# Will this change to a Trainium2 kernel pass its check?

The kernel runs 3 model parts in a row (bertl, olmo1, exaone) on the 8 cores of one Trainium2 chip. It is written with Tile and Bass and kept as a source tree under src/, which a build step joins into one file. The check builds it, runs it in the instruction-level simulator with the race detector on, and compares the outputs with a reference. The source before the change passes.

## The change

~~~diff
--- a/src/bertl/config.py
+++ b/src/bertl/config.py
@@ -1,7 +1,8 @@
 NAMES = "x w_q b_q w_k b_k w_v b_v w_o b_o g_a b_a w_up b_up w_down b_down g_m b_m".split()
 VECTORS = "b_q b_k b_v b_o g_a b_a b_down g_m b_m b_up".split()
 BQ, BK, BV, BO, GA, BA, BD, GM, BM, BU = 0, 2, 4, 6, 14, 22, 30, 38, 46, 54
-VEC_ROWS = 86
+VEC_ROWS = 70
+OWN, PEER = 0, 1
 TOK = 96
 EPS = 0
 def tensors(k):
--- a/src/bertl/ffn.py
+++ b/src/bertl/ffn.py
@@ -1,51 +1,75 @@
 from src.bertl import plan
-from src.bertl.config import BD, BU, TOK
+from src.bertl.config import BD, BU, OWN, PEER, TOK
 from src.common import norms
-from src.common.banks import emptied, hold, keep_warm, work
+from src.common.banks import emptied, filled, hold, keep_warm, work
+from src.common.exchange import PAIR, to_peer
 from src.common.kit import ACT, ALU
 from src.common.stream import fetched, rows_view, slot
-def up(k):
-    for q in range(8):
+def up(k, who):
+    x = k.t[("h1", "h1_peer")[who]]
+    for q in range(4):
         w = rows_view(slot(k, plan.N_UP + q), 8, 512)
         fetched(k, k.pe, plan.N_UP + q)
         for a in range(2):
-            b, r = work(plan.W_UP + 2 * q + a)
+            b, r = work(plan.W_UP + 8 * who + 2 * q + a)
             k.pe.wait_ge(k.free[b], r)
             if q + a == 0:
-                keep_warm(k, b, 10)
-                k.pe.wait_ge(k.sem("b_h1"), 8)
+                start(k, who, b)
             for z in range(2):
                 i = 2 * a + z
                 for m in range(8):
-                    mm = k.pe.matmul(k.bank[b][:, z * TOK : z * TOK + TOK], w[:, m, i * 128 : i * 128 + 128], k.t["h1"][:, m, :], start=m == 0, stop=m == 7)
+                    mm = k.pe.matmul(k.bank[b][:, z * TOK : z * TOK + TOK], w[:, m, i * 128 : i * 128 + 128], x[:, m, :], start=m == 0, stop=m == 7)
             mm.then_inc(k.ready[b])
             k.act.wait_ge(k.ready[b], r + 1)
             for z in range(2):
                 i = 4 * q + 2 * a + z
-                op = k.act.activation(k.t["hid"][:, i, :], k.bank[b][:, z * TOK : z * TOK + TOK], ACT.Gelu_apprx_tanh, bias=k.t["b_vec"][:, BU + i : BU + i + 1])
+                op = k.act.activation(k.t["hid"][:, who, i, :], k.bank[b][:, z * TOK : z * TOK + TOK], ACT.Gelu_apprx_tanh, bias=k.t["b_vec"][:, BU + i : BU + i + 1])
             op.then_inc(k.free[b])
-def down(k):
-    banks = [hold(plan.L_DOWN + z) for z in range(2)]
-    for b, r in banks:
+def start(k, who, b):
+    if who == PEER:
+        k.pe.wait_ge(k.sem("r_b_h1"), PAIR)
+        return
+    keep_warm(k, b, 10)
+    k.pe.wait_ge(k.sem("b_h1"), 8)
+    k.pool.wait_ge(k.sem("b_h1"), 8)
+    to_peer(k, k.t["h1_peer"][:].rearrange("p m c -> p (m c)"), k.t["h1"][:].rearrange("p m c -> p (m c)"), "r_b_h1")
+def down(k, who):
+    uses = [plan.L_DOWN + 2 * (who == OWN) + z for z in range(2)]
+    for u in uses:
+        b, r = hold(u)
         k.pe.wait_ge(k.free[b], r)
-    for q in range(8):
+    for q in range(4):
         w = rows_view(slot(k, plan.N_DOWN + q), 4, 1024)
         fetched(k, k.pe, plan.N_DOWN + q)
         for a in range(2):
-            b, r = work(plan.W_UP + 2 * q + a)
-            k.pe.wait_ge(k.free[b], r + 1)
+            k.pe.wait_ge(*emptied(k, work, plan.W_UP + 8 * who + 2 * q + a))
         for i in range(4):
             for m in range(8):
-                out = k.bank[banks[m // 4][0]][:, m % 4 * TOK : m % 4 * TOK + TOK]
-                mm = k.pe.matmul(out, w[:, i, m * 128 : m * 128 + 128], k.t["hid"][:, 4 * q + i, :], start=q + i + m % 4 == 0,
-                                 stop=q == 7 and i == 3 and m % 4 == 3, skip_group_check=True)
-                if q == 7 and i == 3 and m % 4 == 3:
-                    mm.then_inc(k.ready[banks[m // 4][0]])
-        if q < 7:
+                b, r = hold(uses[m // 4])
+                mm = k.pe.matmul(k.bank[b][:, m % 4 * TOK : m % 4 * TOK + TOK], w[:, i, m * 128 : m * 128 + 128], k.t["hid"][:, who, 4 * q + i, :],
+                                 start=q + i + m % 4 == 0, stop=q == 3 and i == 3 and m % 4 == 3, skip_group_check=True)
+                if q == 3 and i == 3 and m % 4 == 3:
+                    mm.then_inc(k.ready[b])
+        if q < 3 and who == OWN:
             mm.then_inc(k.sem("b_down_read"))
+    (send_part if who == PEER else residual)(k, uses)
+def send_part(k, uses):
+    for z, u in enumerate(uses):
+        b, r = hold(u)
+        engine = (k.act, k.dve)[z]
+        engine.wait_ge(*filled(k, hold, u))
+        dst, src = k.t["y_part"][:, 4 * z : 4 * z + 4, :], k.bank[b][:, : 4 * TOK].rearrange("p (m c) -> p m c", m=4)
+        copy = k.act.copy(dst, src) if z == 0 else k.dve.tensor_copy(dst, src)
+        copy.then_inc(k.free[b])
+        k.pool.wait_ge(*emptied(k, hold, u))
+    to_peer(k, k.t["y_peer"][:].rearrange("p m c -> p (m c)"), k.t["y_part"][:].rearrange("p m c -> p (m c)"), "r_b_y")
     k.dve.wait_ge(k.sem("b_x1n"), 8)
+    k.dve.wait_ge(k.sem("r_b_y"), PAIR)
+    k.dve.tensor_tensor(k.t["x1n"][:], k.t["x1n"][:], k.t["y_peer"][:], ALU.add).then_inc(k.sem("b_x1n"))
+def residual(k, uses):
+    k.dve.wait_ge(k.sem("b_x1n"), 9)
     for m in range(8):
-        b, r = banks[m // 4]
+        b, r = hold(uses[m // 4])
         if m % 4 == 0:
             k.dve.wait_ge(k.ready[b], r + 1)
         op = k.dve.scalar_tensor_tensor(k.t["y"][:, m, :], k.bank[b][:, m % 4 * TOK : m % 4 * TOK + TOK], k.t["b_vec"][:, BD + m : BD + m + 1],
@@ -53,6 +77,6 @@
         op.then_inc(k.free[b] if m % 4 == 3 else k.sem("b_y"))
         if m % 4 == 3:
             k.dve.wait_ge(k.sem("b_y"), m - m // 4)
-            k.dve.wait_ge(*emptied(k, hold, plan.L_DOWN + m // 4))
+            k.dve.wait_ge(*emptied(k, hold, uses[m // 4]))
             norms.add_tiles(k, k.t["y"][:, m - 3 : m + 1, :], k.t["fsum"][:, m // 4, :])
 
--- a/src/bertl/loads.py
+++ b/src/bertl/loads.py
@@ -13,10 +13,10 @@
     out.append(Load([(v[:64], src[:64]), (v[64:], src[64:])], filled(k, work, plan.W_QKV + 6)))
     for i in range(2):
         out.append(block(k, plan.N_O + i, w["w_o"][i * 512 : i * 512 + 512, :], 4, 1024, filled(k, work, plan.W_OUT + 7)))
-    for q in range(8):
-        out.append(block(k, plan.N_UP + q, w["w_up"][:, q * 512 : q * 512 + 512], 8, 512, filled(k, work, plan.W_UP + 2 * q + 1)))
-    for q in range(8):
-        read = (k.sem("b_down_read"), q + 1) if q < 7 else filled(k, hold, plan.L_DOWN + 1)
+    for q in range(4):
+        out.append(block(k, plan.N_UP + q, w["w_up"][:, q * 512 : q * 512 + 512], 8, 512, filled(k, work, plan.W_UP + 8 + 2 * q + 1)))
+    for q in range(4):
+        read = (k.sem("b_down_read"), q + 1) if q < 3 else filled(k, hold, plan.L_DOWN + 3)
         out.append(block(k, plan.N_DOWN + q, w["w_down"][q * 512 : q * 512 + 512, :], 4, 1024, read))
     return out
 def fetch_block_rows(k, pid):
--- a/src/bertl/plan.py
+++ b/src/bertl/plan.py
@@ -14,8 +14,8 @@
 L_MIX = 0
 L_NORM_A = L_MIX + 2
 L_DOWN = L_NORM_A + 2
-L_NORM_M = L_DOWN + 2
+L_NORM_M = L_DOWN + 4
 L_END = L_NORM_M + 2
-N_QK, N_V, N_O, N_UP, N_DOWN = 0, 1, 2, 4, 12
-N_END = N_DOWN + 8
+N_QK, N_V, N_O, N_UP, N_DOWN = 0, 1, 2, 4, 8
+N_END = N_DOWN + 4
 
--- a/src/common/arena.py
+++ b/src/common/arena.py
@@ -9,8 +9,8 @@
     "ones_f": (1248, [128, 128], F32),
     "ones_h": (1760, [128, 2, 128], BF),
     "eps": (2272, [128, 2], F32),
-    "b_vec": (2304, [128, 86], F32),
-    "b_raw": (2656, [86, 128], BF),
+    "b_vec": (2304, [128, 70], F32),
+    "b_raw": (2656, [70, 128], BF),
     "scaled_bq": (2912, [128, 2], F32),
     "y0": (3072, [128, 8, 96], BF),
     "y0_rows": (4608, [96, 1024], BF),
@@ -42,7 +42,10 @@
     "rstd": (38560, [128, 2, 96], F32),
     "h1": (39328, [128, 8, 96], BF),
     "x1n": (40864, [128, 8, 96], F32),
-    "hid": (43936, [128, 32, 96], BF),
+    "hid": (43936, [128, 2, 16, 96], BF),
+    "h1_peer": (10752, [128, 8, 96], BF),
+    "y_peer": (12288, [128, 8, 96], F32),
+    "y_part": (68608, [128, 8, 96], F32),
     "y": (50080, [128, 8, 96], F32),
 }
 OLMO1 = {
@@ -63,8 +66,12 @@
     "trig_raw": (58112, [128, 2, 4, 2, 64], BF),
     "fsum": (60416, [128, 2, 96], F32),
     "stat2": (50688, [128, 3, 8], F32),
-    "part_o": (61440, [128, 2, 2048], BF),
-    "recv_o": (39936, [128, 2, 2048], BF),
+    "part_o0": (16384, [128, 2048], BF),
+    "part_o1": (69632, [128, 2048], BF),
+    "recv_o0": (39936, [128, 2048], BF),
+    "recv_o1": (44032, [128, 2048], BF),
+    "recv_o2": (61440, [128, 2048], BF),
+    "recv_o3": (65536, [128, 2048], BF),
     "ht": (0, [128, 2, 8, 16, 32], BF),
     "hid2": (16384, [128, 8, 256], BF),
     "gate": (20480, [128, 2, 256], F32),
--- a/src/common/exchange.py
+++ b/src/common/exchange.py
@@ -14,6 +14,13 @@
             k.pool.remote_dma(place(arm.logical % CORES), src, remote_sem=k.sem(arrival), local_sem=k.sem("rows_sent"), pid=peer.peer_pid,
                               routing_id=peer.peer_routing_id, dma_engine_mask=peer.peer_dma_mask)
             k.pool.sem_inc(k.sem(arrival), AT_RANK0)
+PAIR = 16
+def to_peer(k, out, src, arrival):
+    for arm in k.pool.switch_core_id(n=128):
+        peer = get_cc_xor_peer_info(arm.logical, 1)
+        assert peer.peer_dma_mask.bit_count() == PAIR
+        k.pool.remote_dma(out, src, remote_sem=k.sem(arrival), local_sem=k.sem("pair_sent"), pid=peer.peer_pid, routing_id=peer.peer_routing_id,
+                          dma_engine_mask=peer.peer_dma_mask)
 def rows_sent(k, sends):
     for arm in k.pool.switch_core_id(n=128):
         peer = route(arm.logical)
--- a/src/common/shards.py
+++ b/src/common/shards.py
@@ -2,6 +2,7 @@
 QUAD = ("core_b", "hbm")
 SPEC = {
     "bertl_w_q": (None, QUAD), "bertl_w_k": (None, QUAD), "bertl_w_v": (None, QUAD),
+    "bertl_w_up": (None, "hbm"), "bertl_b_up": ("hbm",), "bertl_w_down": ("hbm", None),
     "bertl_b_q": (QUAD,), "bertl_b_k": (QUAD,), "bertl_b_v": (QUAD,),
     "olmo1_w_q": (None, ALL), "olmo1_w_k": (None, ALL), "olmo1_w_v": (None, ALL), "olmo1_w_o": (ALL, None),
     "olmo1_w_gate": (None, ALL), "olmo1_w_up": (None, ALL), "olmo1_w_down": (ALL, None),
--- a/src/exaone/keys.py
+++ b/src/exaone/keys.py
@@ -15,9 +15,8 @@
     last.then_inc(k.ready[b])
     engine = (k.act, k.dve)[j % 2]
     engine.wait_ge(k.ready[b], r + 1)
-    if j < 4:
-        for t in (2, 3):
-            engine.wait_ge(k.sem(f"o_mid_sent{t}"), 16)
+    if j in (4, 5):
+        engine.wait_ge(k.sem("o_mid_sent3"), 16)
     dst = k.t["kt"][:, j, :]
     copy = k.act.copy(dst, out) if j % 2 == 0 else k.dve.tensor_copy(dst, out)
     copy.then_inc(k.free[b])
--- a/src/exaone/loads.py
+++ b/src/exaone/loads.py
@@ -14,7 +14,7 @@
         out.append(Load([(v[:, :4], src[:, :4]), (v[:, 4:], src[:, 4:])], release[z]))
     return out
 def keys(k):
-    return cache(k, before.N_KEYS, tensors(k)["k_past"], [filled(k, turn, base("keys", j, ring=1)) for j in (3, 7)])
+    return cache(k, before.N_KEYS, tensors(k)["k_past"], [filled(k, turn, base("keys", j, ring=1)) for j in (3, 5)])
 def weight_loads(k):
     w = tensors(k)
     out = [block(k, plan.N_Q, w["w_q"], 16, 256, None)]
--- a/src/olmo1/oproj.py
+++ b/src/olmo1/oproj.py
@@ -1,5 +1,5 @@
-from src.common.banks import emptied, filled, hold, work
-from src.common.exchange import ARRIVED, CREDIT, give_credit, scatter
+from src.common.banks import emptied, hold, work
+from src.common.exchange import ARRIVED, scatter
 from src.common.kit import ALU
 from src.common.stream import fetched, rows_view, slot
 from src.olmo1 import plan
@@ -19,7 +19,7 @@
     engine.wait_ge(k.ready[b], r + 1)
     if t >= 2 and n < 2:
         engine.wait_ge(k.sem(f"o_mid_sent{t - 2}"), 16)
-    dst = k.t["part_o"][:, t % 2, n * 512 : n * 512 + 512]
+    dst = k.t[f"part_o{t % 2}"][:, n * 512 : n * 512 + 512]
     copy = k.act.copy(dst, k.bank[b]) if n % 2 == 0 else k.dve.tensor_copy(dst, k.bank[b])
     copy.then_inc(k.free[b])
     if n == 3:
@@ -27,21 +27,16 @@
 def send(k, t):
     for n in range(4):
         k.pool.wait_ge(*emptied(k, work, base("op", t, n)))
-    if t >= 2:
-        k.pool.wait_ge(k.sem(f"r_o_mid_credit{t - 2}"), CREDIT)
-    scatter(k, k.t["recv_o"][:, t % 2, :], k.t["part_o"][:, t % 2, :], f"r_o_mid{t}", "R (S c) f -> S (R c) f", sent=f"o_mid_sent{t}")
+    scatter(k, k.t[f"recv_o{t}"][:], k.t[f"part_o{t % 2}"][:], f"r_o_mid{t}", "R (S c) f -> S (R c) f", sent=f"o_mid_sent{t}")
 def add_up(k, t):
     b, r = work(base("sum", t))
     k.pe.wait_ge(k.sem(f"r_o_mid{t}"), ARRIVED)
     k.pe.wait_ge(k.free[b], r)
     for m in range(16):
-        mm = k.pe.matmul(k.bank[b][:, m * 16 : m * 16 + 16], k.t["recv_o"][:, t % 2, m * 128 : m * 128 + 128], k.tab["sum16"], start=True, stop=True)
+        mm = k.pe.matmul(k.bank[b][:, m * 16 : m * 16 + 16], k.t[f"recv_o{t}"][:, m * 128 : m * 128 + 128], k.tab["sum16"], start=True, stop=True)
     mm.then_inc(k.ready[b])
     k.dve.wait_ge(k.ready[b], r + 1)
     ps = k.bank[b][:, :256].rearrange("p (z m c) -> p z m c", z=2, m=8)
     res = k.t["y0"][:, :, 32 + t * 16 : 48 + t * 16].unsqueeze(1).to_broadcast([128, 2, 8, 16])
     k.dve.tensor_tensor(k.t["x2"][:, :, t * 16 : t * 16 + 16].rearrange("p (z m) c -> p z m c", z=2), ps, res, ALU.add).then_inc(k.free[b])
-    if t < 2:
-        k.pool.wait_ge(*filled(k, work, base("sum", t)))
-        give_credit(k, f"r_o_mid_credit{t}")
 
--- a/src/order.py
+++ b/src/order.py
@@ -10,8 +10,8 @@
     return out + [("mix", 1, 0), ("mix", 1, 1)]
 def ops(t):
     return [("op", t, n) for n in range(4)]
-MIDDLE = attention() + ops(2)[:3] + [("sum", 0)] + ops(2)[3:] + ops(3)[:3] + [("sum", 1)] + ops(3)[3:] + [("mean", 0), ("keys", 4), ("keys", 5), ("scale", 0)]
-MIDDLE += [("sum", 2), ("keys", 6), ("sum", 3), ("mean", 1), ("keys", 7), ("scale", 1)] + [("keys", j) for j in range(4)]
+MIDDLE = attention() + ops(2) + ops(3) + [("sum", 0), ("sum", 1), ("mean", 0), ("keys", 6), ("keys", 7), ("scale", 0)]
+MIDDLE += [("sum", 2), ("keys", 4), ("sum", 3), ("mean", 1), ("keys", 5), ("scale", 1)] + [("keys", j) for j in range(4)]
 G = [[(z, 1, i) for z in ("gate", "up")] for i in range(8)]
 D = [[("down", t, n) for n in range(4)] for t in range(4)]
 LAST = [(z, 0, i) for i in range(8) for z in ("gate", "up")] + D[0] + D[1] + [("red", 0), ("hand_over",)] + G[0] + [("rows", 0)]
--- a/src/schedule.py
+++ b/src/schedule.py
@@ -9,6 +9,7 @@
 from src.bertl import qkv as b_qkv
 from src.bertl import rows as b_rows
 from src.bertl import turn_x as b_turn_x
+from src.bertl.config import OWN, PEER, VEC_ROWS
 from src.bertl.config import VECTORS as B_VECTORS
 from src.bertl.config import tensors as b_tensors
 from src.common import arena, banks, constants, stream
@@ -78,16 +79,14 @@
     b_loads.fetch_own_rows(k, pid)
     stream.issue(k, loads, 2, 10)
     k.sp.wait_ge(k.sem("r_b_mix"), ARRIVED)
-    stream.issue(k, loads, 10, 23)
-    k.sp.wait_ge(k.sem("r_o_n"), ARRIVED)
-    stream.issue(k, loads, 23, 32)
+    stream.issue(k, loads, 10, 26)
     k.sp.wait_ge(k.sem("r_o_h1"), ARRIVED)
-    stream.issue(k, loads, 32, len(loads))
+    stream.issue(k, loads, 26, len(loads))
 def bertl(k):
     constants.make(k)
     b_turn_x.block_positions(k)
     b_qkv.project_qk(k)
-    constants.to_columns(k, k.t["b_raw"], k.t["b_vec"], 86, "b_vec_in", 160, b_plan.T_VEC)
+    constants.to_columns(k, k.t["b_raw"], k.t["b_vec"], VEC_ROWS, "b_vec_in", 160, b_plan.T_VEC)
     b_qkv.project_v(k)
     b_qkv.copy_out(k)
     b_turn_x.own_positions(k)
@@ -99,8 +98,10 @@
     b_oproj.run(k)
     b_norm_a.run(k)
     o_fold.diagonals(k)
-    b_ffn.up(k)
-    b_ffn.down(k)
+    for who in (OWN, PEER):
+        b_ffn.up(k, who)
+    for who in (PEER, OWN):
+        b_ffn.down(k, who)
     b_norm_m.run(k)
 def olmo1(k):
     o_handoff.run(k)
@@ -117,10 +118,11 @@
 STEPS |= {"d3": e_out.ffn_part, "fin": e_out.sum_ffn, "fin_norm": e_final.run, "fin_rows": e_final.rows}
 def end(k):
     k.pool.wait_ge(k.sem("sent"), SENT + 16 * 3)
-    k.pool.wait_ge(k.sem("credits_out"), 64)
+    k.pool.wait_ge(k.sem("credits_out"), 32)
     for t in range(4):
         k.pool.wait_ge(k.sem(f"o_mid_sent{t}"), 16)
         k.pool.wait_ge(k.sem(f"o_sent{t}"), 16)
+    k.pool.wait_ge(k.sem("pair_sent"), 32)
     rows_sent(k, 5)
     k.pool.sem_inc(k.sem("end"), 1)
 
~~~

## Review

The diff adds or splits several tiles in src/common/arena.py: h1_peer at 10752, y_peer at 12288, y_part at 68608, part_o0 at 16384, part_o1 at 69632 and recv_o0 to recv_o3. Which tiles of the unchanged file lie on those byte ranges?

~~~text
$ cat -n src/common/arena.py | sed -n '1,80p'
1	from src.common.kit import BF, F32
2	SLOTS, SLOT = 15, 8192
3	CONST, RING = 0, 11264
4	WORK = RING + SLOTS * SLOT
5	END = WORK + 78592
6	SIZE = {BF: 2, F32: 4}
7	CONSTANTS = {
8	    "tab": (0, [128, 612], BF),
9	    "ones_f": (1248, [128, 128], F32),
10	    "ones_h": (1760, [128, 2, 128], BF),
11	    "eps": (2272, [128, 2], F32),
12	    "b_vec": (2304, [128, 86], F32),
13	    "b_raw": (2656, [86, 128], BF),
14	    "scaled_bq": (2912, [128, 2], F32),
15	    "y0": (3072, [128, 8, 96], BF),
16	    "y0_rows": (4608, [96, 1024], BF),
17	    "trig": (6656, [128, 2, 512], BF),
18	    "o_vec": (8704, [128, 32], F32),
19	    "e_vec": (8832, [128, 32], F32),
20	    "e_gain": (8960, [128, 2], F32),
21	    "turn": (8992, [128, 3, 128], F32),
22	    "mean64": (10528, [128, 128], F32),
23	    "hid3": (11040, [128, 4, 16], BF),
24	    "one_col": (11168, [128, 1], F32),
25	}
26	BERTL = {
27	    "tab_f": (0, [128, 612], F32),
28	    "xb": (2560, [128, 3, 1024], BF),
29	    "xo": (8704, [96, 1024], BF),
30	    "xt": (10752, [128, 8, 384], BF),
31	    "xot": (16896, [128, 8, 96], BF),
32	    "q": (18432, [128, 2, 384], BF),
33	    "k": (19968, [128, 2, 384], BF),
34	    "v": (21504, [128, 3, 256], BF),
35	    "p": (23040, [128, 4, 384], BF),
36	    "pt": (26112, [128, 2, 3, 384], BF),
37	    "stat": (30720, [128, 3, 12], F32),
38	    "mix": (30880, [128, 8, 2, 3, 16], BF),
39	    "mixr": (32416, [128, 8, 96], BF),
40	    "x1": (33952, [128, 8, 96], F32),
41	    "sq": (37024, [128, 8, 96], BF),
42	    "rstd": (38560, [128, 2, 96], F32),
43	    "h1": (39328, [128, 8, 96], BF),
44	    "x1n": (40864, [128, 8, 96], F32),
45	    "hid": (43936, [128, 32, 96], BF),
46	    "y": (50080, [128, 8, 96], F32),
47	}
48	OLMO1 = {
49	    "nt": (0, [128, 8, 8, 64], BF),
50	    "nord": (8192, [128, 8, 512], BF),
51	    "ab": (16384, [128, 2, 2, 512], BF),
52	    "diag_g": (18432, [128, 16, 128], BF),
53	    "q2": (20480, [128, 2, 512], BF),
54	    "k2": (22528, [128, 2, 512], BF),
55	    "v2": (24576, [128, 4, 256], BF),
56	    "p2": (26624, [128, 4, 512], BF),
57	    "pt2": (30720, [128, 2, 1280], BF),
58	    "n0": (53248, [128, 8, 64], F32),
59	    "n0_sq": (55296, [128, 8, 64], BF),
60	    "nb": (56320, [128, 8, 64], BF),
61	    "root2": (50176, [128, 2, 64], F32),
62	    "o_raw": (57856, [32, 128], BF),
63	    "trig_raw": (58112, [128, 2, 4, 2, 64], BF),
64	    "fsum": (60416, [128, 2, 96], F32),
65	    "stat2": (50688, [128, 3, 8], F32),
66	    "part_o": (61440, [128, 2, 2048], BF),
67	    "recv_o": (39936, [128, 2, 2048], BF),
68	    "ht": (0, [128, 2, 8, 16, 32], BF),
69	    "hid2": (16384, [128, 8, 256], BF),
70	    "gate": (20480, [128, 2, 256], F32),
71	    "recv": (22528, [128, 2, 2048], BF),
72	    "part": (30720, [128, 2048], BF),
73	    "x2": (35840, [128, 16, 64], F32),
74	    "c2": (53248, [128, 2, 16, 32], F32),
75	    "sq2": (57344, [128, 2, 16, 32], BF),
76	    "hb": (59392, [128, 2, 16, 32], BF),
77	    "mix2": (48128, [128, 2, 512], BF),
78	    "y1t": (51200, [128, 4, 16, 16], BF),
79	    "rows0": (53248, [128, 2048], BF),
80	    "rows1": (57344, [128, 2048], BF),
~~~

In src/common/arena.py h1_peer and y_peer fall on xt (line 30) and nord (line 50), part_o0 falls on ab, diag_g and hid2 (lines 51, 52, 69), recv_o0 and recv_o1 fall on h1, x1n and hid. The table goes on past line 80: which further tiles lie on 16384 to 20480 and 39936 to 73728?

~~~text
$ cat -n src/common/arena.py | sed -n '81,150p'
81	    "rows2": (0, [128, 2048], BF),
82	    "rows3": (4096, [128, 2048], BF),
83	    "kt": (61440, [128, 8, 1024], BF),
84	    "ones_g": (77824, [128, 128], F32),
85	}
86	EXAONE = {
87	    "dup": (61440, [128, 2, 3, 128], F32),
88	    "cs_raw": (64512, [1, 2, 32], BF),
89	    "cs": (64640, [1, 2, 128], F32),
90	    "e_raw": (65664, [32, 128], BF),
91	    "gain_raw": (65920, [2, 2, 64], BF),
92	    "turn_sin": (66176, [128, 3, 128], F32),
93	    "x3e": (39936, [128, 8, 256], BF),
94	    "o3e": (44032, [128, 8, 256], BF),
95	    "qf": (48128, [128, 3, 16], F32),
96	    "qf_sq": (48320, [128, 48], F32),
97	    "root3": (48512, [128, 2, 48], F32),
98	    "qr": (48896, [128, 5, 16], BF),
99	    "qp": (49056, [128, 8, 4, 16], BF),
100	    "stat3": (50688, [64, 8], F32),
101	    "prod": (50816, [64, 4, 16], F32),
102	    "vn": (51072, [16, 64], BF),
103	    "d3e": (61440, [128, 8, 256], BF),
104	    "p3": (65536, [64, 1024], BF),
105	    "pt3": (67584, [128, 8, 64], BF),
106	    "diag": (68608, [64, 16, 64], F32),
107	    "mix3": (72704, [64, 64], F32),
108	    "mix3e": (72960, [64, 4, 64], BF),
109	    "mt3": (73472, [128, 2, 16], BF),
110	    "sq3": (73536, [128, 16, 16], F32),
111	    "part3": (74560, [128, 16], F32),
112	    "t3": (74624, [128, 16, 16], F32),
113	    "x31": (75648, [128, 16, 16], F32),
114	    "x31b": (76672, [128, 16, 16], BF),
115	    "o3m": (77184, [128, 256], BF),
116	    "d3m": (65536, [128, 256], BF),
117	    "y2": (66048, [128, 16, 16], BF),
118	    "y2_rows": (68608, [16, 2048], BF),
119	    "gate3": (78336, [128, 4, 16], F32),
120	    "one_row": (67712, [1, 128], F32),
121	}
122	def place(k):
123	    nc = k.nc
124	    base = (nc.sbuf_base + 31) // 32 * 32
125	    slab = nc.alloc_sbuf_tensor("slab", [128, END // 4], F32)
126	    areas = [(CONST, RING, CONSTANTS), (WORK, END, BERTL), (WORK, END, OLMO1), (WORK, END, EXAONE)]
127	    areas.append((RING, WORK, {f"slot{i}": (i * SLOT, [128, SLOT // 2], BF) for i in range(SLOTS)}))
128	    for start, end, plan in areas:
129	        for name, (at, shape, dtype) in plan.items():
130	            size = SIZE[dtype]
131	            for n in shape[1:]:
132	                size *= n
133	            assert start + at + size <= end, name
134	            k.t[name] = nc.alloc_sbuf_tensor_at(name, shape, dtype, offset=base + start + at)
~~~

src/common/arena.py lines 83 to 92 put kt over all of recv_o2, recv_o3 and part_o1, and dup, cs_raw, cs, e_raw, gain_raw and turn_sin over recv_o2 and recv_o3, while y_part meets recv_o3 and part_o1. The diff changes MIDDLE in src/order.py: what is the full order of steps, and which follow the part_o sends?

~~~text
$ cat -n src/order.py | sed -n '1,50p'
1	from src.olmo1 import plan
2	def attention():
3	    ops = [("op", t, n) for t in range(2) for n in range(4)]
4	    out = []
5	    for i in range(13):
6	        out += [("scores", i)] * (i < 8) + [("weigh", i - 1)] * (1 <= i < 9) + [("turned", i - 3)] * (3 <= i < 11)
7	        if i == 8:
8	            out += [("mix", 0, 0), ("mix", 0, 1)]
9	        out += ops[2 * (i - 9) : 2 * (i - 8)] if i > 8 else []
10	    return out + [("mix", 1, 0), ("mix", 1, 1)]
11	def ops(t):
12	    return [("op", t, n) for n in range(4)]
13	MIDDLE = attention() + ops(2)[:3] + [("sum", 0)] + ops(2)[3:] + ops(3)[:3] + [("sum", 1)] + ops(3)[3:] + [("mean", 0), ("keys", 4), ("keys", 5), ("scale", 0)]
14	MIDDLE += [("sum", 2), ("keys", 6), ("sum", 3), ("mean", 1), ("keys", 7), ("scale", 1)] + [("keys", j) for j in range(4)]
15	G = [[(z, 1, i) for z in ("gate", "up")] for i in range(8)]
16	D = [[("down", t, n) for n in range(4)] for t in range(4)]
17	LAST = [(z, 0, i) for i in range(8) for z in ("gate", "up")] + D[0] + D[1] + [("red", 0), ("hand_over",)] + G[0] + [("rows", 0)]
18	LAST += [("project",), G[1][0], ("head_norm",), G[1][1], ("rotate",), G[2][0], ("score",), G[2][1], ("red", 1), G[3][0], ("weights",), G[3][1], ("mix3",)]
19	LAST += [*G[4], ("rows", 1), ("mixed",), ("o3",), *G[5], *G[6], ("x31",), G[7][0], ("x31_norm",), G[7][1], *D[2][:2], ("gu3",), *D[2][2:], D[3][0], ("d3",)]
20	LAST += [*D[3][1:3], ("red", 2), D[3][3], ("fin",), ("rows", 2), ("fin_norm",), ("red", 3), ("rows", 3), ("fin_rows",)]
21	ORDER = MIDDLE + LAST
22	USES = {"scores": (1, 0, 0), "weigh": (0, 0, 0), "turned": (0, 1, 0), "mix": (0, 0, 1), "op": (1, 0, 0), "sum": (1, 0, 0), "mean": (0, 0, 1), "scale": (0, 0, 1)}
23	USES |= {"keys": (0, 1, 0), "gate": (1, 0, 0), "up": (0, 0, 0), "down": (1, 0, 0), "red": (1, 0, 0), "rows": (0, 2, 0), "hand_over": (0, 0, 0)}
24	USES |= {"project": (2, 0, 0), "head_norm": (1, 0, 0), "rotate": (1, 0, 0), "score": (1, 0, 2), "weights": (0, 1, 0), "mix3": (1, 0, 2), "mixed": (1, 0, 0)}
25	USES |= {"o3": (1, 0, 0), "x31": (1, 0, 0), "x31_norm": (1, 0, 0), "gu3": (1, 0, 0), "d3": (1, 0, 0), "fin": (1, 0, 0), "fin_norm": (1, 0, 0), "fin_rows": (0, 2, 0)}
26	BASE = {}
27	_at = (plan.W_END, plan.T_END, plan.L_END)
28	for _step in ORDER:
29	    BASE[_step] = _at
30	    _at = tuple(x + y for x, y in zip(_at, USES[_step[0]]))
31	def base(*step, ring=0):
32	    return BASE[step][ring]
~~~

The diff also changes src/schedule.py at its loads, its bertl function and its end: in which order do the engines receive the bertl, olmo1 and constant steps?

~~~text
$ cat -n src/schedule.py | sed -n '56,135p'
56	            nc.sync.dma_start(out=outs[0][:, :], in_=k.dram["y0"][:, :])
57	            for t in range(4):
58	                if t == 3:
59	                    nc.sync.dma_start(out=outs[2][:, :], in_=k.t["y2_rows"][:])
60	                nc.sync.dma_start(out=outs[1][t * 128 : t * 128 + 128, :], in_=rows[t][:])
61	def body(k, pid):
62	    constants.fetch(k)
63	    constants.fetch_rows(k, k.act, k.t["b_raw"], [b_tensors(k)[n] for n in B_VECTORS], "b_vec_in")
64	    k.pool.wait_ge(k.sem("full1"), 32)
65	    constants.fetch_rows(k, k.pool, k.t["o_raw"], [o_tensors(k)[n] for n in ("g_a", "g_m")], "o_vec_in")
66	    o_loads.fetch_small(k)
67	    e_loads.fetch_small(k)
68	    loads = b_loads.weight_loads(k) + o_loads.weight_loads(k, e_loads.keys(k)) + e_loads.weight_loads(k)
69	    stream_loads(k, loads, pid)
70	    bertl(k)
71	    olmo1(k)
72	    for step in ORDER:
73	        STEPS[step[0]](k, *step[1:])
74	    end(k)
75	def stream_loads(k, loads, pid):
76	    b_loads.fetch_block_rows(k, pid)
77	    stream.issue(k, loads, 0, 2)
78	    b_loads.fetch_own_rows(k, pid)
79	    stream.issue(k, loads, 2, 10)
80	    k.sp.wait_ge(k.sem("r_b_mix"), ARRIVED)
81	    stream.issue(k, loads, 10, 23)
82	    k.sp.wait_ge(k.sem("r_o_n"), ARRIVED)
83	    stream.issue(k, loads, 23, 32)
84	    k.sp.wait_ge(k.sem("r_o_h1"), ARRIVED)
85	    stream.issue(k, loads, 32, len(loads))
86	def bertl(k):
87	    constants.make(k)
88	    b_turn_x.block_positions(k)
89	    b_qkv.project_qk(k)
90	    constants.to_columns(k, k.t["b_raw"], k.t["b_vec"], 86, "b_vec_in", 160, b_plan.T_VEC)
91	    b_qkv.project_v(k)
92	    b_qkv.copy_out(k)
93	    b_turn_x.own_positions(k)
94	    b_attention.run(k)
95	    b_oproj.exchange(k)
96	    constants.to_columns(k, k.t["o_raw"], k.t["o_vec"], 32, "o_vec_in", 32, o_plan.T_VEC)
97	    o_trig.run(k)
98	    e_setup.run(k)
99	    b_oproj.run(k)
100	    b_norm_a.run(k)
101	    o_fold.diagonals(k)
102	    b_ffn.up(k)
103	    b_ffn.down(k)
104	    b_norm_m.run(k)
105	def olmo1(k):
106	    o_handoff.run(k)
107	    b_rows.run(k)
108	    o_fold.run(k)
109	    o_qkv.run(k)
110	    b_rows.send(k)
111	STEPS = {"scores": o_attention.scores, "weigh": o_attention.weigh, "turned": o_attention.turned, "mix": o_attention.mix, "op": o_oproj.run}
112	STEPS |= {"sum": o_oproj.add_up, "mean": o_norm_m.mean, "scale": o_norm_m.scale, "keys": e_keys.run}
113	STEPS |= {"gate": o_gate_up.gate, "up": o_gate_up.up, "down": o_down.run, "red": o_reduce.run, "rows": o_reduce.rows}
114	STEPS |= {"hand_over": e_query.hand_over, "project": e_query.project, "head_norm": e_query.head_norm, "rotate": e_query.rotate}
115	STEPS |= {"score": e_softmax.score, "weights": e_softmax.weights, "mix3": e_values.mix, "mixed": e_values.mixed}
116	STEPS |= {"o3": e_out.attention_part, "x31": e_out.sum_attention, "x31_norm": e_out.after_attention, "gu3": e_ffn.run}
117	STEPS |= {"d3": e_out.ffn_part, "fin": e_out.sum_ffn, "fin_norm": e_final.run, "fin_rows": e_final.rows}
118	def end(k):
119	    k.pool.wait_ge(k.sem("sent"), SENT + 16 * 3)
120	    k.pool.wait_ge(k.sem("credits_out"), 64)
121	    for t in range(4):
122	        k.pool.wait_ge(k.sem(f"o_mid_sent{t}"), 16)
123	        k.pool.wait_ge(k.sem(f"o_sent{t}"), 16)
124	    rows_sent(k, 5)
125	    k.pool.sem_inc(k.sem("end"), 1)
~~~

src/schedule.py line 98 runs e_setup in bertl before the MIDDLE steps of src/order.py lines 13 to 14, and gate and up follow them at line 17. Since part_o0 at 16384 shares bytes with hid2, ab and diag_g, which lines read or write hid2, ab, diag_g or nord, and which wait for o_mid_sent, pair_sent or credits_out?

~~~text
$ grep -rnE 'o_mid_sent|"hid2"|"ab"|"diag_g"|"nord"|"nt"|"xt"|"xot"|"y_part"|credits_out|give_credit|pair_sent|rows_sent|b_h1"|b_x1n"|b_down_read|filled\(k, hold, b?_?plan.L_DOWN|L_DOWN' src
src/olmo1/down.py:15:        mm = k.pe.matmul(k.bank[b], k.t["hid2"][:, kk, t % 2 * 128 : t % 2 * 128 + 128], w[:, kk % 2, n * 512 : n * 512 + 512], start=kk == 0, stop=kk == 7)
src/olmo1/reduce.py:2:from src.common.exchange import ARRIVED, give_credit, to_rank0
src/olmo1/reduce.py:17:        give_credit(k, f"r_o_credit{t}")
src/olmo1/handoff.py:21:    gather(k, k.t["nt"][:].rearrange("p s m c -> p s (m c)"), k.t["nb"][:].rearrange("p m c -> p (m c)"), "r_o_n", "R p f -> S p R f")
src/olmo1/fold.py:9:        k.dve.tensor_scalar(k.t["diag_g"][:, i, :], k.tab["ident"], k.t["o_vec"][:, GA + i : GA + i + 1], None, ALU.mult).then_inc(k.sem("o_diag"))
src/olmo1/fold.py:21:                k.pe.matmul(out, k.t["diag_g"][:, m, :], w[:, m, :], start=True, stop=False)
src/olmo1/fold.py:22:                mm = k.pe.matmul(out, k.t["diag_g"][:, 8 + m, :], w[:, 8 + m, :], start=False, stop=True)
src/olmo1/qkv.py:11:    nat = k.t["nt"][:].rearrange("p s m (t c) -> p m t s c", t=4)
src/olmo1/qkv.py:41:        op = k.dve.tensor_tensor(k.t["ab"][:, i % 2, z, :], k.bank[b][:], k.t["trig"][:, z, :], ALU.mult)
src/olmo1/qkv.py:46:    k.pe.matmul(k.bank[b][:], k.tab["ident"], k.t["ab"][:, i % 2, 0, :], start=True, stop=False)
src/olmo1/qkv.py:47:    k.pe.matmul(k.bank[b][:], k.tab["rot128"], k.t["ab"][:, i % 2, 1, :], start=False, stop=True).then_inc(k.ready[b])
src/olmo1/qkv.py:53:        k.dve.tensor_copy(k.t["nord"][:, m, :].rearrange("p (t s c) -> p t s c", t=4, s=8), nat[:, m]).then_inc(k.sem("o_nord"))
src/olmo1/qkv.py:58:        mm = k.pe.matmul(k.bank[b][:, :256], k.t["nord"][:, m, t * 128 : t * 128 + 128], w[:, m, :], start=m == 0, stop=m == 7)
src/olmo1/gate_up.py:31:    k.dve.tensor_tensor(k.t["hid2"][:, i, :], k.t["gate"][:, n % 2, :], ps[:, 256:], ALU.mult).then_inc(k.free[b])
src/olmo1/oproj.py:2:from src.common.exchange import ARRIVED, CREDIT, give_credit, scatter
src/olmo1/oproj.py:21:        engine.wait_ge(k.sem(f"o_mid_sent{t - 2}"), 16)
src/olmo1/oproj.py:32:    scatter(k, k.t["recv_o"][:, t % 2, :], k.t["part_o"][:, t % 2, :], f"r_o_mid{t}", "R (S c) f -> S (R c) f", sent=f"o_mid_sent{t}")
src/olmo1/oproj.py:46:        give_credit(k, f"r_o_mid_credit{t}")
src/bertl/norm_a.py:19:            k.dve.tensor_scalar(k.t["h1"][:, m, :], x1[:, m, :], g, b, ALU.mult, ALU.add).then_inc(k.sem("b_h1"))
src/bertl/norm_a.py:21:            k.act.activation(k.t["h1"][:, m, :], x1[:, m, :], ACT.Identity, bias=b, scale=g).then_inc(k.sem("b_h1"))
src/bertl/norm_a.py:22:        k.pool.tensor_scalar(k.t["x1n"][:, m, :], x1[:, m, :], g, b, ALU.mult, ALU.add).then_inc(k.sem("b_x1n"))
src/bertl/turn_x.py:14:        src, dst = out.rearrange("p (m c) -> p m c", m=8), k.t["xt"][:, :, t * 128 : t * 128 + 128]
src/bertl/turn_x.py:30:    k.dve.tensor_copy(k.t["xot"][:], out[:, :768].rearrange("p (m c) -> p m c", m=8)).then_inc(k.free[b])
src/bertl/plan.py:16:L_DOWN = L_NORM_A + 2
src/bertl/plan.py:17:L_NORM_M = L_DOWN + 2
src/bertl/ffn.py:16:                k.pe.wait_ge(k.sem("b_h1"), 8)
src/bertl/ffn.py:28:    banks = [hold(plan.L_DOWN + z) for z in range(2)]
src/bertl/ffn.py:45:            mm.then_inc(k.sem("b_down_read"))
src/bertl/ffn.py:46:    k.dve.wait_ge(k.sem("b_x1n"), 8)
src/bertl/ffn.py:56:            k.dve.wait_ge(*emptied(k, hold, plan.L_DOWN + m // 4))
src/bertl/loads.py:19:        read = (k.sem("b_down_read"), q + 1) if q < 7 else filled(k, hold, plan.L_DOWN + 1)
src/bertl/qkv.py:8:    xt = k.t["xt"]
src/bertl/qkv.py:24:    xt, wv = k.t["xt"], rows_view(slot(k, plan.N_V), 8, 256)
src/bertl/oproj.py:28:        k.dve.scalar_tensor_tensor(k.t["x1"][:, m, :], k.bank[b][:, :TOK], k.t["b_vec"][:, BO + m : BO + m + 1], k.t["xot"][:, m, :], ALU.add, ALU.add).then_inc(k.free[b])
src/schedule.py:15:from src.common.exchange import ARRIVED, AT_RANK0, SENT, rows_sent
src/schedule.py:120:    k.pool.wait_ge(k.sem("credits_out"), 64)
src/schedule.py:122:        k.pool.wait_ge(k.sem(f"o_mid_sent{t}"), 16)
src/schedule.py:124:    rows_sent(k, 5)
src/common/arena.py:30:    "xt": (10752, [128, 8, 384], BF),
src/common/arena.py:31:    "xot": (16896, [128, 8, 96], BF),
(51 lines in all)
~~~

The steps gate and up of src/schedule.py line 113 follow keys in ORDER, and hid2 at 16384 is where the diff puts part_o0: which waits stand ahead of the steps gate and up in the olmo1 gate_up module?

~~~text
$ cat -n src/olmo1/gate_up.py | sed -n '1,50p'
1	from src.common.banks import emptied, work
2	from src.common.exchange import ARRIVED
3	from src.common.kit import ACT, ALU
4	from src.common.stream import fetched, rows_view, slot
5	from src.olmo1 import plan
6	from src.order import base
7	def gate(k, half, i):
8	    b, r = work(base("gate", half, i))
9	    k.pe.wait_ge(k.free[b], r)
10	    if i == 0:
11	        k.pe.wait_ge(k.sem(f"r_o_h{half}"), ARRIVED)
12	    project(k, half, i, 0, k.bank[b])
13	def project(k, half, i, z, ps):
14	    x = k.t["ht"][:, half].rearrange("p s m (t c) -> p m t s c", t=2)
15	    n = plan.N_GU + i // 2 * 2 + z
16	    fetched(k, k.pe, n)
17	    w = rows_view(slot(k, n), 16, 256)
18	    for m in range(16):
19	        mm = k.pe.matmul(ps[:, z * 256 : z * 256 + 256], w[:, m, i % 2 * 128 : i % 2 * 128 + 128], x[:, m], start=m == 0, stop=m == 15)
20	    return mm
21	def up(k, half, i):
22	    b, r = work(base("gate", half, i))
23	    ps = k.bank[b]
24	    project(k, half, i, 1, ps).then_inc(k.ready[b])
25	    n = half * 8 + i
26	    k.act.wait_ge(k.ready[b], r + 1)
27	    if n >= 2:
28	        k.act.wait_ge(*emptied(k, work, base("gate", (n - 2) // 8, (n - 2) % 8)))
29	    k.act.activation(k.t["gate"][:, n % 2, :], ps[:, :256], ACT.Silu).then_inc(k.sem("o_gate"))
30	    k.dve.wait_ge(k.sem("o_gate"), n + 1)
31	    k.dve.tensor_tensor(k.t["hid2"][:, i, :], k.t["gate"][:, n % 2, :], ps[:, 256:], ALU.mult).then_inc(k.free[b])
~~~

src/olmo1/gate_up.py lines 21 to 31 write hid2 on DVE after r_o_h0 and o_gate, with no wait for o_mid_sent2 there; nord is written in src/olmo1/qkv.py line 53. The hazards are hid2 over send 2 of part_o0, peer tiles over xt, recv_o0 over h1, remote recv_o writes and a changed credit count. In the exchange file, what orders two sends of scatter?

~~~text
$ cat -n src/common/exchange.py | sed -n '1,75p'
1	from concourse.replica_groups import get_cc_xor_peer_info
2	from src.common.kit import CORES, GROUPS
3	ARRIVED = 16
4	CREDIT = 16
5	SENT = 16 * 4
6	def route(logical):
7	    rank = logical % CORES
8	    return get_cc_xor_peer_info(logical, rank) if rank else None
9	AT_RANK0 = sum(route(r).peer_dma_mask.bit_count() for r in range(1, CORES))
10	def to_rank0(k, place, src, arrival):
11	    for arm in k.pool.switch_core_id(n=128):
12	        peer = route(arm.logical)
13	        if peer:
14	            k.pool.remote_dma(place(arm.logical % CORES), src, remote_sem=k.sem(arrival), local_sem=k.sem("rows_sent"), pid=peer.peer_pid,
15	                              routing_id=peer.peer_routing_id, dma_engine_mask=peer.peer_dma_mask)
16	            k.pool.sem_inc(k.sem(arrival), AT_RANK0)
17	def rows_sent(k, sends):
18	    for arm in k.pool.switch_core_id(n=128):
19	        peer = route(arm.logical)
20	        if peer:
21	            k.pool.wait_ge(k.sem("rows_sent"), sends * peer.peer_dma_mask.bit_count())
22	def scatter(k, out, src, arrival, pattern, first=False, sent="sent"):
23	    return k.pool.remote_dma_broadcast_einops(out, src, remote_sem=k.sem(arrival), local_sem=k.sem(sent), rearrange=pattern,
24	                                              bir_kernel_barrier=GROUPS if first else None)
25	def gather(k, out, src, arrival, pattern, sent="sent"):
26	    return k.pool.remote_dma_broadcast_einops(out, src, remote_sem=k.sem(arrival), local_sem=k.sem(sent), repeat=pattern)
27	def give_credit(k, credit):
28	    return k.pool.remote_sem_update_broadcast(k.sem(credit), k.sem("credits_out"), replica_group_size=8)
~~~

Whether the DVE write of hid2 at src/olmo1/gate_up.py line 31 is held by the wait for o_mid_sent3 in the keys steps, which the diff moves, turns on queue order: what do docs/ say of the order of remote DMAs on a queue and of what the race detector accepts?

~~~text
$ grep -rnE 'remote_dma|race detector|[Rr]ace|FIFO|in order|same queue|same ring|out of order' docs
(library or docs, not printed)
~~~

In the exchange file, lines 22 to 26, scatter and gather each take a sent argument, by default "sent", and no queue order is stated. The diff lets src/schedule.py issue loads up to 26, with 12 in bertl, before r_o_h1: which olmo1 loads are indices 12 to 25, and does N_GU begin below 26?

~~~text
$ grep -rnE '^(N_|L_|W_|T_)|N_QK|N_Q\b|N_V|N_O|N_GU|N_KEYS|N_FOLD|N_END|Load\(|block\(k|def weight_loads|def block|for .* in range|out \+=|o_mid_sent' src/olmo1
src/olmo1/down.py:9:    for kk in range(8):
src/olmo1/down.py:27:    for n in range(4):
src/olmo1/trig.py:8:    for z in range(2):
src/olmo1/trig.py:9:        for t in range(4):
src/olmo1/reduce.py:9:    for m in range(16):
src/olmo1/reduce.py:21:    for z in range(2):
src/olmo1/reduce.py:25:        for m in range(8):
src/olmo1/plan.py:2:W_FOLD = before.W_END
src/olmo1/plan.py:3:W_QKV = W_FOLD + 12
src/olmo1/plan.py:5:W_END = W_QKV + len(QKV_ORDER)
src/olmo1/plan.py:6:T_VEC = before.T_NEXT
src/olmo1/plan.py:7:T_TRIG = T_VEC + 1
src/olmo1/plan.py:8:T_END = before.T_END
src/olmo1/plan.py:9:L_NORM = before.L_END
src/olmo1/plan.py:10:L_END = L_NORM + 2
src/olmo1/plan.py:11:N_QKV = before.N_END
src/olmo1/plan.py:12:N_KEYS = N_QKV + 3
src/olmo1/plan.py:13:N_O = N_KEYS + 2
src/olmo1/plan.py:14:N_GU = N_O + 1
src/olmo1/plan.py:15:N_DOWN = N_GU + 8
src/olmo1/plan.py:16:N_END = N_DOWN + 4
src/olmo1/handoff.py:13:    for m in range(8):
src/olmo1/fold.py:8:    for i in range(16):
src/olmo1/fold.py:12:    for z in range(3):
src/olmo1/fold.py:13:        w = rows_view(slot(k, plan.N_QKV + z), 16, 256)
src/olmo1/fold.py:14:        fetched(k, k.pe, plan.N_QKV + z)
src/olmo1/fold.py:15:        for i in range(4):
src/olmo1/fold.py:18:            for a in range(2):
src/olmo1/fold.py:30:    for i in range(4):
src/olmo1/attention.py:37:    for a in range(t + 1):
src/olmo1/attention.py:42:    for a in range(t + 1):
src/olmo1/attention.py:53:    for a in range(last + 1):
src/olmo1/loads.py:6:def weight_loads(k, keys):
src/olmo1/loads.py:9:    out = [block(k, plan.N_QKV + z, w[n], 16, 256, used[z]) for z, n in enumerate(("w_q", "w_k", "w_v"))]
src/olmo1/loads.py:10:    out += keys
src/olmo1/loads.py:11:    out.append(block(k, plan.N_O, w["w_o"], 2, 2048, filled(k, work, base("op", 3, 3))))
src/olmo1/loads.py:12:    for q in range(4):
src/olmo1/loads.py:14:            out.append(block(k, plan.N_GU + 2 * q + z, w[n][:, q * 256 : q * 256 + 256], 16, 256, filled(k, work, base("gate", 1, 2 * q + 1))))
src/olmo1/loads.py:15:    for i in range(4):
src/olmo1/loads.py:16:        out.append(block(k, plan.N_DOWN + i, w["w_down"][i * 256 : i * 256 + 256, :], 2, 2048, filled(k, work, base("down", 3, 3))))
(58 lines in all)
~~~

N_GU to N_GU+7 are indices 18 to 25 by src/olmo1/plan.py lines 11 to 14 with the diff's N_END of 12, so the changed schedule issues all gate and up weights before r_o_h1, and no load holds hid2. Does lib/concourse say whether the race detector orders two remote DMAs of one queue, so that o_mid_sent3 also covers send 2?

~~~text
$ grep -rnE '([Rr]ace.*(dma|DMA|queue|order|clock|detect))|((dma|DMA|queue|ring).*(FIFO|fifo|in order|happens|race|completion order))|vector.?clock|happens.before' lib/concourse
(library or docs, not printed)
~~~

Does docs/trainium-docs/engines/05-dma-engines.md order the completion of two sends of the queue that carries sends 2 and 3 from src/common/exchange.py line 23?

~~~text
$ grep -rnE '(order|FIFO|overtak|race|outstanding|concurrent).*(queue|ring|descriptor|DMA)|(queue|ring|descriptor|DMA).*(order|FIFO|overtak|race)' docs/trainium-docs/engines/05-dma-engines.md
(library or docs, not printed)
~~~

The diff shards bertl_w_up and bertl_w_down over hbm in src/common/shards.py, while to_peer takes the peer by xor 1 of the core number: which lines of src set the axes core_b and hbm and the group sizes, and does hbm turn on the lowest bit?

~~~text
$ grep -rnE 'hbm|core_b|CORES|GROUPS|o_mid_sent' src
src/olmo1/oproj.py:21:        engine.wait_ge(k.sem(f"o_mid_sent{t - 2}"), 16)
src/olmo1/oproj.py:32:    scatter(k, k.t["recv_o"][:, t % 2, :], k.t["part_o"][:, t % 2, :], f"r_o_mid{t}", "R (S c) f -> S (R c) f", sent=f"o_mid_sent{t}")
src/schedule.py:16:from src.common.kit import BF, CORES, Kit
src/schedule.py:55:        if arm.logical % CORES == 0:
src/schedule.py:122:        k.pool.wait_ge(k.sem(f"o_mid_sent{t}"), 16)
src/common/kit.py:4:GROUPS = [list(range(8))]
src/common/kit.py:5:CORES = 8
src/common/exchange.py:2:from src.common.kit import CORES, GROUPS
src/common/exchange.py:7:    rank = logical % CORES
src/common/exchange.py:9:AT_RANK0 = sum(route(r).peer_dma_mask.bit_count() for r in range(1, CORES))
src/common/exchange.py:14:            k.pool.remote_dma(place(arm.logical % CORES), src, remote_sem=k.sem(arrival), local_sem=k.sem("rows_sent"), pid=peer.peer_pid,
src/common/exchange.py:24:                                              bir_kernel_barrier=GROUPS if first else None)
src/common/shards.py:1:ALL = ("core_a", "core_b", "hbm")
src/common/shards.py:2:QUAD = ("core_b", "hbm")
src/exaone/keys.py:20:            engine.wait_ge(k.sem(f"o_mid_sent{t}"), 16)
~~~

The axes in src/common/shards.py lines 1 to 2 end with hbm, which likely makes it the lowest bit; those lines do not prove it. The o_mid_sent waits outside the end are src/olmo1/oproj.py line 21 and src/exaone/keys.py line 20. By docs/trainium-docs/engines/05-dma-engines.md, on a single queue of a single SDMA engine a completed descriptor shows that those before it have done their reads, not their writes; between the 16 engines no order holds. Does the detector report hid2 against send 2?

## Verdict

1. The change splits bertl's FFN over a core pair, gives each o_mid turn its own recv_o, and moves part_o0 to 16384..20480.
2. Arena lines 51, 52 and 69: ab and diag_g lie there earlier, and hid2 takes exactly those bytes. Before, part_o lay under kt alone among the later olmo1 tiles; keys.py lines 18-20 waited for o_mid_sent2 and o_mid_sent3.
3. Of the o_mid_sent semaphores, keys 4 and 5 now wait for o_mid_sent3 alone. That covers part_o1, whose 69632..73728 is kt 4 and 5. No step before the end waits for o_mid_sent2, the send that reads part_o0 last.
4. gate_up.py line 31 writes hid2 on DVE after o_gate; line 11 waits for r_o_h0. In MIDDLE, scale 0 stands before sum 2, so r_o_h0 does not require send 2 to be finished. GU loads are indices 18-25, issued before r_o_h1.
5. Own sum 2 proves arrivals at this core, not that its own send to the others has been read.
6. recv_o2 and recv_o3 over dup and turn_sin: e_setup is traced before the handoff, likely closed. h1_peer over xt: the mix exchange, likely closed. Down slots follow b_down_read and L_DOWN+3. Pair bits, the 16-engine mask and credits_out at 32 stay open, weighed small.
7. Queue order may make send 3 imply send 2's reads, but the detector likely counts semaphores. Likely result: a race between the hid2 write and send 2.

Forecast: data race.

## The check

~~~text
tile_stack_bertl_olmo1_exaone.py: 47 modules, 1785 lines
E   concourse.bass_interp.WorkerRaceCondition: Worker process crashed during simulation: 2 (exit code 1), 4 (exit code 1), 5 (exit code 1), 8 (exit code 1)
E   Worker 2 raised bass_rust.RaceCondition: Single-core race (core 1)
E   WRITE(timed_kernel/hid2_158) without proper synchronization with prior op READ(timed_kernel/part_o0_151) that updates o_mid_sent2 to 16, but this WRITE only waited on o_mid_sent2 >= 0. The prior op reads the source of core 1's remote-DMA group 7: 8 of 8 directions arrived; core 1 semaphore 183: arrival value 2, this WRITE is ordered after 16; core 3 semaphore 183: arrival value 10, this WRITE is ordered after 0; core 5 semaphore 183: arrival value 10, this WRITE is ordered after 0; core 7 semaphore 183: arrival value 10, this WRITE is ordered after 0; core 2 semaphore 183: arrival value 10, this WRITE is ordered after 0; core 0 semaphore 183: arrival value 12, this WRITE is ordered after 0; core 4 semaphore 183: arrival value 12, this WRITE is ordered after 0; core 6 semaphore 183: arrival value 12, this WRITE is ordered after 0 (semaphore values counted in increments since the start of the program).
E   Prior Instruction I-3150 :  PL RemoteDMABroadcastHostgenTriggerAnt wait:S[free3]>=22 out=[dt.bfloat16@timed_kernel/recv_o2_155_set:[[2048, 128], [1, 2048]]] in=[dt.bfloat16@timed_kernel/part_o0_151_set:[[2048, 128], [1, 2048]]] contiguous_bytes=4096 remote_sem=183 remote_sem_name=r_o_mid2 local_sem_update=SyncUpdate(sync_type='semaphore', id=184, ant_name='o_mid_sent2', update_mode='sem-add-imm', update_value=16, update_reg=None) src_stride_d=4194304 src_stride_i=262144 src_stride_j=0 dst_stride_s=4194304 dst_stride_i=262144 dst_stride_j=0 dim_i=16 dim_j=1 dst_shared=False cce=0 cce_dtype=0 replica_group_size=8 port_peer_only=False  layer=timed_kernel
E   Current Instruction I-3540 : DVE TensorTensor wait:S[o_gate]>=1 out=[dt.bfloat16@timed_kernel/hid2_158_set:[[2048, 128], [1, 256]]] in=[dt.float32@timed_kernel/gate_159_set:[[512, 128], [1, 256]], dt.float32@psum_set+256:[[4096, 128], [1, 256]]] op=AluOpType.mult  update:S[free0]++1 layer=timed_kernel
E   Prior READ AP: PhysicalAccessPattern(ap=[[2048, 16], [1, 2048]], offset=0, dtype=dt.bfloat16, dynamic_ap_info=None, memref='timed_kernel/part_o0_151', memsetref='timed_kernel/part_o0_151_set', shape_register=None, bass_ap=None)
E   Current WRITE AP: PhysicalAccessPattern(ap=[[2048, 128], [1, 256]], offset=0, dtype=dt.bfloat16, dynamic_ap_info=None, memref='timed_kernel/hid2_158', memsetref='timed_kernel/hid2_158_set', shape_register=None, bass_ap=None)
E   Shadow view of prior READ:1270
E   Shadow view of current WRITE:1706
E   Prior Instruction Traceback:
E     File "test_sim_stack_bertl_olmo1_exaone.py", line 1161, in test_tile_stack_bertl_olmo1_exaone
E       _rtest()
E     File "test_sim_stack_bertl_olmo1_exaone.py", line 867, in test_tile_stack_bertl_olmo1_exaone
E       _ret = tile_stack_bertl_olmo1_exaone_kernel(tc, ins, outs)
E     File "src/main.py:6, in tile_stack_bertl_olmo1_exaone_kernel
E       schedule__run(tc, ins, outs)
E     File "src/schedule.py:54, in schedule__run
E       schedule__body(k, pid)
E     File "src/schedule.py:74, in schedule__body
E       schedule__STEPS[step[0]](k, *step[1:])
E     File "src/olmo1/oproj.py:26, in olmo1_oproj__run
E       olmo1_oproj__send(k, t)
E     File "src/olmo1/oproj.py:30, in olmo1_oproj__send
E       common_exchange__scatter(k, k.t[f"recv_o{t}"][:], k.t[f"part_o{t % 2}"][:], f"r_o_mid{t}", "R (S c) f -> S (R c) f", sent=f"o_mid_sent{t}")
E     File "src/common/exchange.py:30, in common_exchange__scatter
E       return k.pool.remote_dma_broadcast_einops(out, src, remote_sem=k.sem(arrival), local_sem=k.sem(sent), rearrange=pattern,
E     File "concourse/bass.py", line 830, in remote_dma_broadcast_einops
E   Current Instruction Traceback:
E     File "test_sim_stack_bertl_olmo1_exaone.py", line 1161, in test_tile_stack_bertl_olmo1_exaone
E       _rtest()
E     File "test_sim_stack_bertl_olmo1_exaone.py", line 867, in test_tile_stack_bertl_olmo1_exaone
E       _ret = tile_stack_bertl_olmo1_exaone_kernel(tc, ins, outs)
E     File "src/main.py:6, in tile_stack_bertl_olmo1_exaone_kernel
E       schedule__run(tc, ins, outs)
E     File "src/schedule.py:54, in schedule__run
E       schedule__body(k, pid)
E     File "src/schedule.py:74, in schedule__body
E       schedule__STEPS[step[0]](k, *step[1:])
E     File "src/olmo1/gate_up.py:31, in olmo1_gate_up__up
E       k.dve.tensor_tensor(k.t["hid2"][:, i, :], k.t["gate"][:, n % 2, :], ps[:, 256:], common_kit__ALU.mult).then_inc(k.free[b])
E   caused by RuntimeError: in instruction I-3540: OpDebugInfo(OpDebugInfoData { op_name: None, tensorizer_id: None, filename: Some("tile_stack_bertl_olmo1_exaone.py"), lineno: Some(1487), bass_funcname: Some("olmo1_gate_up__up"), kernel_name: Some("test_tile_stack_bertl_olmo1_exaone:timed_kernel"), 
E   (The other workers' errors are in this exception's `raised`, and on stderr.)
1 failed
~~~

## Finding the cause

The message answers yes: the DVE write of hid2 at src/olmo1/gate_up.py line 31 races with the part_o0 read of the third send, with o_mid_sent2 waited on at 0. Workers 4, 5 and 8 also crashed. Does check.log carry their messages?

~~~text
$ grep -rnE 'RaceCondition|without proper synchronization|Deadlock|deadlock' check.log
33:bass_rust.RaceCondition: Single-core race (core 3)
99:bass_rust.RaceCondition: Single-core race (core 7)
165:bass_rust.RaceCondition: Single-core race (core 4)
231:bass_rust.RaceCondition: Single-core race (core 1)
293:E   concourse.bass_interp.WorkerRaceCondition: Worker process crashed during simulation: 2 (exit code 1), 4 (exit code 1), 5 (exit code 1), 8 (exit code 1)
294:E   Worker 2 raised bass_rust.RaceCondition: Single-core race (core 1)
295:E   WRITE(timed_kernel/hid2_158) without proper synchronization with prior op READ(timed_kernel/part_o0_151) that updates o_mid_sent2 to 16, but this WRITE only waited on o_mid_sent2 >= 0. The prior op reads the source of core 1's remote-DMA group 7: 8 of 8 directions arrived; core 1 semaphore 183: arrival value 2,
~~~

check.log lines 33, 99, 165 and 231 name single-core races on cores 3, 7, 4 and 1; the printed lines give the pair of tiles, hid2 and part_o0, for core 1 (line 295). Does a DVE wait for o_mid_sent2 ahead of the first hid2 write cure the race and leave no other?

The race detector names the DVE write of hid2 (src/olmo1/gate_up.py line 31) and the remote DMA read of part_o0 by the send of t=2, which raises o_mid_sent2 to 16. The changed arena puts part_o0 at 16384 in 4096 bytes, exactly the bytes of hid2. The DVE write waits for o_gate, and its PE input for r_o_h0, which scale 0 feeds before sum 2 in MIDDLE; so the other cores' arrivals of send 2 (semaphore 183) are not ordered before it. Before the change, part_o lay at 61440 under kt, and keys 0 to 3 waited for o_mid_sent2 and o_mid_sent3. The change moved the tile and dropped the o_mid_sent2 wait from src/exaone/keys.py without giving one to hid2, the next writer of those bytes.

~~~diff
--- a/src/olmo1/gate_up.py
+++ b/src/olmo1/gate_up.py
@@ -27,6 +27,8 @@
     if n >= 2:
         k.act.wait_ge(*emptied(k, work, base("gate", (n - 2) // 8, (n - 2) % 8)))
     k.act.activation(k.t["gate"][:, n % 2, :], ps[:, :256], ACT.Silu).then_inc(k.sem("o_gate"))
+    if n == 0:
+        k.dve.wait_ge(k.sem("o_mid_sent2"), 16)
     k.dve.wait_ge(k.sem("o_gate"), n + 1)
     k.dve.tensor_tensor(k.t["hid2"][:, i, :], k.t["gate"][:, n % 2, :], ps[:, 256:], ALU.mult).then_inc(k.free[b])
 
~~~

The hid2 race should go away: the DVE waits for o_mid_sent2 at 16 before its first hid2 write, and the later writes follow on the same engine. The send needs no hid2 result, so no cycle of waits is expected. The check likely passes.

~~~text
tile_stack_bertl_olmo1_exaone.py: 47 modules, 1787 lines
Relative error of output 0 in the simulator: 2.945e-03
Relative error of output 1 in the simulator: 5.687e-03
Relative error of output 2 in the simulator: 8.551e-03
1 passed
~~~

## Why

The change put part_o0 at offset 16384 in src/common/arena.py, on the 4096 bytes of hid2. The send of t=2 reads part_o0 and raises o_mid_sent2, but src/exaone/keys.py no longer waited for that semaphore, and the DVE write of hid2 in src/olmo1/gate_up.py line 31 had no such wait. The message for core 1 is a RaceCondition between that write and that read, with o_mid_sent2 waited on at 0. With a DVE wait for o_mid_sent2 at 16 before the first hid2 write and no other edit, the check passed. In these versions, the next tile on the bytes of a part_o buffer was written without a reported race where its writer waited for that buffer's last send, and raced where that wait was missing.

Read before the verdict: src/common/arena.py:1-80, src/common/arena.py:81-150, src/order.py:1-50, src/schedule.py:56-135, src/olmo1/gate_up.py:1-50, src/common/exchange.py:1-75.
